# Will this change to a Trainium2 kernel pass its check?

The kernel runs 3 model parts in a row (eva02, sana, gemma270) on the 8 cores of one Trainium2 chip. It is written with Tile and Bass and kept as a source tree under src/, which a build step joins into one file. The check builds it, runs it in the instruction-level simulator with the race detector on, and compares the outputs with a reference. The source before the change passes.

## The change

~~~diff
--- a/src/common/env.py
+++ b/src/common/env.py
@@ -4,13 +4,12 @@
 from src.common.rowbias import RowBias
 from src.common.stream import Stream
 from src.common.vectors import Vectors
-NORMS = ("e_a", "e_a2", "e_m", "e_h", "e_p", "s_a", "s_m")
+NORMS = ("e_a", "e_m", "e_h", "e_p", "s_a", "s_m")
 class Env:
     def __init__(self, tc, arena, ins):
         self.tc, self.arena, self.ins, self.nc = tc, arena, ins, tc.nc
         self.lanes, self.stream, self.consts = Lanes(tc), Stream(tc, arena), Consts(tc, arena)
         e, s, g = (lambda n: ins["eva02_" + n]), (lambda n: ins["sana_" + n]), (lambda n: ins["gemma270_" + n])
-        self.vec_n = Vectors(tc, arena, "vec_n", 3392, [("e_" + n, e(n)) for n in ("g_a", "b_a", "b_q", "b_k", "b_v")])
         self.vec_a = Vectors(tc, arena, "vec_a", 1856, [("e_" + n, e(n)) for n in ("g_m", "b_m", "g_hid", "b_hid")]
                              + [("g_" + n, g(n)) for n in ("g_a", "g_a2", "g_m", "g_m2", "g_qn", "g_kn")] + [("g_" + n, g(n)[0, :]) for n in ("cos", "sin")])
         self.vec_b = Vectors(tc, arena, "vec_b", 2624, [("s_" + n, s(n)) for n in ("g_a", "b_a", "g_m", "b_m", "b_q", "b_mup")], overlap=True)
--- a/src/common/exchange.py
+++ b/src/common/exchange.py
@@ -8,6 +8,13 @@
         self.tc, self.cc, self.sem = tc, cc, dict(zip(NAMES, cc.sems))
     def gather(self, name, out, in_, pattern="R p f -> S p R f", block=False):
         self._broadcast(name, out, in_, block, repeat=pattern)
+    def gathers(self, *transfers, pattern="R p f -> S p R f"):
+        for name, out, in_ in transfers:
+            inc = self.cc.remote_dma_broadcast_einops(out, in_, remote_sem=self.sem[name], local_sem=self.sem["sent"], repeat=pattern)
+            self.cc.wait_inc(self.sem[name], inc, acquire=[out])
+    def left(self, *sources):
+        total = len(sources) * self.tc.nc.gpsimd.remote_dma_broadcast_local_sem_inc
+        self.cc.wait_inc(self.sem["sent"], total, acquire_for_writing=list(sources), block_collective=True)
     def swap(self, name, out, in_, pattern="R P S F -> S P R F", block=False):
         self._broadcast(name, out, in_, block, rearrange=pattern)
     def _broadcast(self, name, out, in_, block, **how):
@@ -42,7 +49,7 @@
                     self.cc.wait_inc(self.sem[name], total, acquire=[out])
                 yield core
 def buffers(t):
-    return [t[n][:] for n in ("b0", "b1", "b2", "b3", "own", "h2T_par", "stat_par", "part_in", "hT_s_par", "every", "h2T_s_par", "part_s_in", "x_in", "x2_all", "parts")]
+    return [t[n][:] for n in ("g0", "g1", "g2", "g3", "own", "h2T_par", "stat_par", "part_in", "hT_s_par", "every", "h2T_s_par", "part_s_in", "x_in", "x2_all", "parts")]
 def opened(tc, t, rows):
     return tc.collective(replica_groups=GROUPS, shared_outs=buffers(t) + [r[:, :] for r in rows], sems=len(NAMES))
 
--- a/src/eva02/attention.py
+++ b/src/eva02/attention.py
@@ -1,50 +1,55 @@
+from src.common.warm import spin
 from src.eva02.mixing import Mixing
 from src.eva02.own_norm import biases, gains
 from src.eva02.pairs import Pairs
 from src.eva02.project import K, Q, V, Projections
 from src.eva02.scores import Maxima
-from src.eva02.tables import tables
+from src.eva02.tables import expand, tables
 BEHIND = {1: [(4, 1)], 2: [(5, 0)], 3: [(5, 1), (6, 0)], 4: [(6, 1)], 5: [(7, 0)], 6: [(7, 1)]}
 SCORES = {1: (0, 1), 9: (9, 10), 10: (), 11: (11, 12), 12: (), 13: (13, 14), 14: (), 16: ()}
 PRODUCTS = {9: (8, 9), 10: (), 11: (10, 11), 12: (), 13: (12, 13), 14: (), 15: (14, 15), 16: ()}
 def projections(env, s, t, pr, mx):
-    pr.by_tokens((K, 0))
+    spin(env.nc, s, env.arena, 7, env.consts.ones, t["m_row"][:, 0:512], 6, [])
     a, b = tables(env, s, t)
+    pr.read[6], pr.read[7] = b[0:1], b[1:2]
+    for q in range(2):
+        for i in (K, Q):
+            pr.part((i, 0), q)
     pr.scale((K, 0), a)
-    pr.finish((Q, 0))
-    pr.read[1], pr.read[3] = b[0:1], b[1:2]
+    pr.scale((Q, 0))
+    pr.part((K, 1), 0)
     pr.turn((K, 0))
-    pr.scale((Q, 0))
-    pr.matmuls((K, 1), range(4))
+    pr.part((Q, 1), 0)
     pr.turn((Q, 0))
-    pr.finish((K, 1), range(4, 8))
-    env.stream.lift("start", s, s.pe, pr.last)
-    mx.pairs.read = {0: pr.read[1], 2: a}
+    mx.pairs.read = {2: a, 0: pr.read[0] + pr.read[1]}
     for u in ((K, 0), (Q, 0)):
         s.pe.wait(*pr.turned[u])
     mx.unit(0, 0, 2)
-    pr.scale((K, 1), b)
-    pr.matmuls((V, 0), range(4))
+    pr.part((K, 1), 1)
     mx.unit(1, 0, 0)
-    pr.finish((V, 0), range(4, 8))
+    pr.part((Q, 1), 1)
+    env.stream.lift("start", s, s.pe, pr.last)
+    pr.scale((K, 1), b, s.pool)
+    pr.scale((Q, 1), (), s.pool)
+    mx.unit(2, 0, 2)
+    pr.part((V, 0), 0)
+    pr.part((V, 0), 1)
     pr.turn((K, 1))
-    mx.unit(2, 0, 2)
-    pr.matmuls((Q, 1), range(4))
     mx.unit(3, 0, 0)
-    pr.finish((Q, 1), range(4, 8))
+    pr.part((V, 1), 0)
     s.pe.wait(*pr.turned[K, 1])
     mx.unit(0, 1, 2)
-    pr.scale((Q, 1))
-    pr.matmuls((V, 1), range(4))
+    pr.part((V, 1), 1)
     mx.unit(1, 1, 0)
     pr.turn((Q, 1))
     mx.unit(2, 1, 2)
     pr.values(0, 6)
     mx.unit(3, 1, 0)
-    pr.finish((V, 1), range(4, 8))
+    mx.pairs.read[1] = pr.read[2]
     mx.pairs.read[3] = pr.read[6] + pr.read[7]
 def run(env, s, t):
     pairs = Pairs(s)
+    expand(env, s, t)
     pr = Projections(env, s, t, gains(env, s, t, biases(env, s, t)))
     mx, mix = Maxima(env, s, t, pairs), Mixing(env, s, t, pairs)
     projections(env, s, t, pr, mx)
@@ -84,6 +89,6 @@
     s.hold(s.act, s.act.n, t["recip"])
     s.reads(env.consts.half, env.consts.first)
     lanes += [(s.pe, end), (s.act, s.act.n - 1)]
-    names = ("expand", "a0", "a1", "a2", "a3", "b0", "b1", "b2", "b3", "w_gain", "bias", "bias16", "raw", "trig", "turn", "qk", "val", "probs", "m_row", "max_part", "max_neg")
+    names = ("angles", "expand", "g0", "g1", "g2", "g3", "w_gain", "gain", "gain16", "bias", "bias16", "b_qkv", "raw", "trig", "turn", "qk", "val", "probs", "m_row", "max_part", "max_neg")
     s.hold_all(lanes, *(t[n] for n in names))
 
--- a/src/eva02/layer.py
+++ b/src/eva02/layer.py
@@ -3,9 +3,11 @@
     section, g = env.lanes.section, lambda n: env.ins["eva02_" + n]
     with section("e_norm") as s:
         own_norm.run(env, s, t, g)
-    ex.to_partner(*((f"h{i}", t[f"b{i}"][:], t[f"a{i}"][:]) for i in range(4)))
+    pieces = [t[f"xT{i}"][:].rearrange("p k c -> p (k c)") for i in range(4)]
+    ex.gathers(*((f"h{i}", t[f"g{i}"][:], pieces[i]) for i in range(4)))
     with section("e_attention") as s:
         attention.run(env, s, t)
+    ex.left(*pieces)
     ex.swap("mix", t["own"][:], t["mix"][:])
     env.stream.settle()
     with section("e_out") as s:
--- a/src/eva02/loads.py
+++ b/src/eva02/loads.py
@@ -1,7 +1,7 @@
 from src.common.stream import Load, by_rows
 from src.eva02.config import CHUNK, chunk
 def loads(g):
-    qkv = [part for i, n in enumerate(("w_q", "w_k", "w_v")) for part in by_rows(g(n), 0, 8, lambda v, i=i: v[:, i], step=8)]
+    qkv = [(lambda v, i=i: v[:, i], g(n)[:, :].rearrange("(p k) c -> p k c", k=8)) for i, n in enumerate(("w_q", "w_k", "w_v"))]
     out = [Load((3, 8, 128), qkv)]
     for a, b in ((0, 3), (3, 6), (6, 8)):
         out.append(Load((b - a, 1024), by_rows(g("w_o"), a, b)))
--- a/src/eva02/mixing.py
+++ b/src/eva02/mixing.py
@@ -1,4 +1,3 @@
-import concourse.bass as bass
 from src.common.ops import FN, MULT
 from src.eva02.config import SCALE, half
 ROWS = [slice(0, 64), slice(64, 128)]
@@ -6,7 +5,6 @@
 class Mixing:
     def __init__(self, env, s, t, pairs):
         self.s, self.t, self.nc, self.ar, self.c, self.pairs = s, t, env.nc, env.arena, env.consts, pairs
-        self.odd = env.nc.vector.partition_id() % 2
         self.at, self.exps, self.p_read, self.rec_read = {}, {}, {}, []
     def dots(self, n, pair=None):
         ch, r = divmod(n, 8)
@@ -52,9 +50,8 @@
             s.dve.wait(s.pe, ready)
             a = s.dve.sig(nc.vector.reciprocal(out=rec[:], in_=o[:, 512:1024]))
             s.dve.wait(s.dve, a)
-        odd = self.odd if ch == 0 else 1 - self.odd
-        out = t["mix"][:].rearrange("p (s two) c -> p two s c", two=2)[:, bass.ds(odd, 1)]
-        n = s.dve.sig(nc.vector.tensor_tensor(out=out, in0=o[:, 0:512].rearrange("p (o s c) -> p o s c", o=1, s=4), in1=rec[:].rearrange("p (o s c) -> p o s c", o=1, s=4), op=MULT))
+        by = lambda ap: ap.rearrange("p (s c) -> p s c", s=8)
+        n = s.dve.sig(nc.vector.tensor_tensor(out=t["mix"][:, :, ch * 64:ch * 64 + 64], in0=by(o[:, 0:512]), in1=by(rec[:]), op=MULT))
         self.rec_read = [(s.dve, n)]
         s.hold(s.dve, n, o, t["mix"], rec)
 
--- a/src/eva02/mlp_in.py
+++ b/src/eva02/mlp_in.py
@@ -7,7 +7,6 @@
 def open_residual(env, s, t):
     nc, ar, c = env.nc, env.arena, env.consts
     env.rows.wait(s)
-    s.pe.wait_dma(env.sem("x_own"), 16)
     env.vec_a.transpose(s, c.ident, 0, 3)
     env.vec_b.transpose(s, c.ident, 0, 2, lane=s.act)
     for cols, bank in OUT_PARTS:
--- a/src/eva02/own_norm.py
+++ b/src/eva02/own_norm.py
@@ -1,94 +1,80 @@
-import concourse.bass as bass
 from src.common.linear import accumulate
 from src.common.norm import RowNorm
 from src.common.ops import ADD, MULT
 from src.common.warm import spin
 from src.eva02.config import EPS, half
-from src.eva02.tables import expand
+SMALL = 5
 def loads(env, s, t, g):
     nc, c = env.nc, env.consts
-    x = lambda q, i: q.dma_start(out=t["x4"][:, i], in_=g("x")[i * 128:i * 128 + 128, :]).then_inc(env.sem(f"x{i}"), 16)
-    for i in range(4):
-        x((nc.sync, nc.scalar)[i % 2], i)
+    for i, queue in enumerate((nc.sync, nc.scalar)):
+        queue.dma_start(out=t["x_own"][:, half(i)], in_=g("x")[:, half(i)]).then_inc(env.sem(f"x{i}"), 16)
+    env.stream.pump(s, 1)
     c.load(nc.scalar)
+    small = lambda dst, src: nc.scalar.dma_start(out=dst, in_=src).then_inc(env.sem("small"), 16)
+    small(t["bias16"][:], g("b_a")[:].rearrange("(p k) -> p k", k=8))
+    small(t["gain16"][:], g("g_a")[:].rearrange("(p k) -> p k", k=8))
+    for i, n in enumerate("qkv"):
+        small(t["b_qkv"][:, i:i + 1], g(f"b_{n}")[:].unsqueeze(1))
     nc.scalar.preload_act_table_set("abs_reciprocal_sqrt_and_small")
-    env.vec_n.load(s, nc.scalar, False)
-    env.stream.pump(s, 1)
-    pid = nc.sync.partition_id()
     for i, n in enumerate(("cos", "sin")):
-        for part in range(2):
-            first = pid % 2 * 512 if part == 0 else 512 - pid % 2 * 512
-            src = g(n)[bass.ds(first, 512), :].rearrange("(t p) c -> p t c", p=128)
-            nc.sync.dma_start(out=t["angles"][:, i, part * 4:part * 4 + 4], in_=src).then_inc(env.sem(f"angles{i}"), 16)
-    nc.sync.dma_start(out=t["x_own"][:], in_=g("x")[bass.ds(pid // 2 * 128, 128), :]).then_inc(env.sem("x_own"), 16)
+        for u in range(2):
+            src = g(n)[u * 512:u * 512 + 512, :].rearrange("(m t) c -> t m c", t=64)
+            nc.sync.dma_start(out=t["angles"][u * 64:u * 64 + 64, i], in_=src).then_inc(env.sem(f"angles{i}"), 16)
     env.vec_a.load(s, nc.sync, True)
     env.rows.load(nc.sync)
     env.vec_b.load(s, nc.sync, False)
 def run(env, s, t, g):
-    nc, ar, c = env.nc, env.arena, env.consts
+    nc, ar, c, xh = env.nc, env.arena, env.consts, t["xh"]
+    zero = s.pool.sig(nc.gpsimd.memset(t["m_row"][:], 0.0))
+    s.hold(s.pool, s.pool.sig(nc.gpsimd.memset(t["parts"][:], 0.0)), t["parts"])
     loads(env, s, t, g)
     c.start(s)
-    norms, xh_read = {}, {}
-    def statistics(i):
-        norms[i] = RowNorm(env, s, ("e_a", "e_a2")[i % 2], EPS)
+    s.pe.wait(s.dve, s.dve.n)
+    spin(nc, s, ar, 6, c.ones, t["m_row"][:, 0:512], 8, [(s.pool, zero)])
+    norm = RowNorm(env, s, "e_a", EPS)
+    for i in range(2):
         s.dve.wait_dma(env.sem(f"x{i}"), 16)
-        for h in range(2):
-            norms[i].chunk(t["x4"][:, i, half(h)])
-        norms[i].finish()
-    def turn(i):
-        xh = t["xh"][:, i % 2]
-        if i > 1:
-            s.dve.wait(s.pe, xh_read[i - 2])
-        s.pe.wait(*norms[i].apply(xh, t["x4"][:, i]))
-        for k in range(8):
-            v = nc.tensor.transpose(ar.bank16(i)[:, k * 128:k * 128 + 128], xh[:, k * 128:k * 128 + 128], c.ident)
-        xh_read[i] = s.pe.sig(v)
-        s.act.wait(s.pe, xh_read[i])
-        a = s.act.sig(nc.scalar.copy(t[f"a{i}"][:].rearrange("p k c -> p (k c)"), ar.bank16(i)))
-        s.hold(s.act, a, t[f"a{i}"], *([ar.pairs[i // 2]] if i % 2 else []))
-    s.pool.sig(nc.gpsimd.memset(t["m_row"][:], 0.0))
-    s.hold(s.pool, s.pool.sig(nc.gpsimd.memset(t["parts"][:], 0.0)), t["parts"])
-    expand(env, s, t)
-    statistics(0)
-    statistics(1)
+        norm.chunk(t["x_own"][:, half(i)])
+    norm.finish()
     ready = c.cast(s)
     s.pe.wait(s.dve, ready)
-    warm = lambda n: spin(nc, s, ar, 6, c.ident, c.half[:].rearrange("p a b -> p (a b)"), n, [])
-    turn(0)
-    warm(4)
-    statistics(2)
-    turn(1)
-    env.vec_n.transpose(s, c.ident, ready, 7, lane=s.act)
-    warm(4)
-    statistics(3)
-    turn(2)
-    warm(2)
-    turn(3)
-    s.hold(s.act, env.vec_n.ready, ar.pairs[3])
+    s.pe.wait(*norm.apply(xh[:], t["x_own"][:]))
+    tiles = xh[:].rearrange("t (p k) -> t k p", k=8)
+    for q, lane in enumerate((s.dve, s.act)):
+        ps = ar.bank16(q)[:, 0:512].rearrange("p (k c) -> p k c", k=4)
+        for k in range(4):
+            v = nc.tensor.transpose(ps[:, k], tiles[:, 4 * q + k], c.ident)
+        lane.wait(s.pe, s.pe.sig(v))
+        for h in range(2):
+            dst, src = t[f"xT{2 * h + q}"], ps[:, :, h * 64:h * 64 + 64]
+            n = lane.sig(nc.scalar.copy(dst[:], src) if lane is s.act else nc.vector.tensor_copy(dst[:], src))
+            s.hold(lane, n, dst)
+        s.hold(lane, n, ar.pairs[0])
+    s.hold(s.pe, s.pe.n, ar.pairs[3])
     nc.scalar.preload_act_table_set("natural_log_exp_and_others")
-    s.uses(t["m_row"], t["x4"], t["xh"], t["x_own"], env.rows.tile, t["angles"])
+    s.uses(t["m_row"], t["x_own"], xh, env.rows.tile)
 def biases(env, s, t):
-    nc, ar, v, w = env.nc, env.arena, env.vec_n, env.stream.peek(0)
-    b16 = s.dve.sig(nc.vector.tensor_copy(t["bias16"][:], v.cols[:, 8:16]))
+    nc, ar, w = env.nc, env.arena, env.stream.peek(0)
     load, _ = env.stream.take(s)
-    s.pe.wait(s.dve, b16)
+    s.pe.wait_dma(env.sem("small"), 16 * SMALL)
     for i in range(3):
         x = accumulate(nc, s, ar.bank(6)[:, i:i + 1], [(w[:, i, k, :], t["bias16"][:, k:k + 1]) for k in range(8)])
     p = s.pe.sig(x)
     def add():
         s.dve.wait(s.pe, p)
-        s.act.wait(s.dve, s.dve.sig(nc.vector.tensor_tensor(out=t["bias"][:], in0=ar.bank(6)[:, 0:3], in1=v.cols[:, 16:19], op=ADD)))
+        s.act.wait(s.dve, s.dve.sig(nc.vector.tensor_tensor(out=t["bias"][:], in0=ar.bank(6)[:, 0:3], in1=t["b_qkv"][:], op=ADD)))
     return load, p, add
 def gains(env, s, t, bias):
-    nc, v, w, (load, p, add) = env.nc, env.vec_n, env.stream.peek(0), bias
+    nc, w, (load, p, add) = env.nc, env.stream.peek(0), bias
+    s.dve.wait_dma(env.sem("small"), 16 * SMALL)
+    s.dve.wait(s.dve, s.dve.sig(nc.vector.tensor_copy(t["gain"][:], t["gain16"][:])))
     s.dve.wait_dma(*env.stream.landed(0))
     counts = []
     for k in range(8):
-        counts.append(s.dve.sig(nc.vector.tensor_scalar(out=t["w_gain"][:, :, k, :], in0=w[:, :, k, :], scalar1=v.cols[:, k:k + 1], scalar2=None, op0=MULT)))
+        counts.append(s.dve.sig(nc.vector.tensor_scalar(out=t["w_gain"][:, :, k, :], in0=w[:, :, k, :], scalar1=t["gain"][:, k:k + 1], scalar2=None, op0=MULT)))
         if k == 4:
             add()
     env.stream.give(s, load, p)
     s.hold(s.dve, counts[-1], env.stream.slot(load))
-    s.reads(v.cols)
     return counts
 
--- a/src/eva02/plan.py
+++ b/src/eva02/plan.py
@@ -4,8 +4,7 @@
     "expand": ([128, 2, 8, 64], BF16, "work", 4096),
     "angles": ([128, 2, 8, 32], BF16, "work", 8192),
     "raw": ([128, 3, 1024], BF16, "work", 9216),
-    "x4": ([128, 4, 1024], BF16, "work", 15360),
-    "xh": ([128, 2, 1024], BF16, "work", 9216),
+    "xh": ([128, 1024], BF16, "work", 9216),
     "w_gain": ([128, 3, 8, 128], BF16, "work", 23552),
     "turn": ([128, 2, 2, 512], BF16, "work", 15360),
     "probs": ([128, 6, 2, 512], BF16, "work", 23552),
@@ -14,6 +13,9 @@
     "xh_m": ([128, 1024], BF16, "work", 37888),
     "bias": ([128, 3], F32, "work", 44032),
     "bias16": ([128, 8], BF16, "work", 44064),
+    "gain16": ([128, 8], BF16, "work", 44096),
+    "gain": ([128, 8], F32, "work", 44128),
+    "b_qkv": ([128, 3], BF16, "work", 44160),
     "x2": ([128, 1024], F32, "work", 0),
     "h2T": ([128, 8, 128], BF16, "land", 17664),
     "gate_b": ([128, 448], F32, "work", 4096),
@@ -39,5 +41,6 @@
     "max_neg": ([128, 2, 8], BF16, "cache", 28800),
     "b_gu": ([128, 2, 1344], BF16, "cache", 28928),
 }
-PLAN |= {f"{h}{i}": ([128, 8, 128], BF16, "cache", 8192 * n + 2048 * i) for n, h in enumerate("ab") for i in range(4)}
+PLAN |= {f"xT{i}": ([128, 4, 64], BF16, "work", 44224 + 512 * i) for i in range(4)}
+PLAN |= {f"g{i}": ([128, 8, 256], BF16, "cache", 4096 * i) for i in range(4)}
 
--- a/src/eva02/project.py
+++ b/src/eva02/project.py
@@ -1,7 +1,7 @@
 from src.common.ops import FN, MULT
 from src.eva02.config import half
 Q, K, V = 0, 1, 2
-BANK = {(K, 0): 0, (K, 1): 1, (Q, 0): 2, (V, 0): 3, (Q, 1): 2, (V, 1): 3}
+BANK = {(K, 0): 0, (Q, 0): 1, (K, 1): 2, (Q, 1): 3, (V, 0): 2, (V, 1): 3}
 TURN = {(K, 0): 6, (Q, 0): 7, (K, 1): 6, (Q, 1): 7}
 class Projections:
     def __init__(self, env, s, t, gained):
@@ -9,25 +9,16 @@
         self.nc, self.ar, self.c = env.nc, env.arena, env.consts
         self.raw, self.scaled, self.rotated, self.turned, self.read = {}, {}, {}, {}, {}
         self.w = t["w_gain"]
-    def _matmul(self, u, k, j, start, stop):
-        out = self.ar.bank(BANK[u])[:, j * 128:j * 128 + 128]
-        return self.nc.tensor.matmul(out, self.w[:, u[0], k, :], self.t[f"{'ab'[u[1]]}{j}"][:, k, :], start=start, stop=stop)
-    def matmuls(self, u, ks):
-        if ks[0] == 0:
-            for w in self.read.get(BANK[u], ()):
-                self.s.pe.wait(*w)
-        for k in ks:
-            for j in range(4):
-                v = self._matmul(u, k, j, k == 0 and j == 0, k == 7 and j == 3)
-        return v
-    def finish(self, u, ks=range(8)):
-        self._raw(u, self.matmuls(u, ks))
-    def by_tokens(self, u):
-        for j in range(4):
-            for k in range(8):
-                self.s.pe.wait(self.s.dve, self.gained[k])
-                v = self._matmul(u, k, j, j == 0 and k == 0, j == 3 and k == 7)
-        self._raw(u, v)
+    def part(self, u, q):
+        s, piece = self.s, self.t[f"g{2 * u[1] + q}"][:].rearrange("p r (k c) -> p r k c", k=4)
+        for w in self.read.get(BANK[u], ()) if q == 0 else ():
+            s.pe.wait(*w)
+        out = self.ar.bank(BANK[u]).rearrange("p (r c) -> p r c", r=8)
+        for k in range(4):
+            s.pe.wait(s.dve, self.gained[4 * q + k])
+            v = self.nc.tensor.matmul(out, self.w[:, u[0], 4 * q + k, :], piece[:, :, k], start=q == 0 and k == 0, stop=q == 1 and k == 3)
+        if q == 1:
+            self._raw(u, v)
     def _raw(self, u, last):
         nc, s, (i, ch) = self.nc, self.s, u
         self.last = s.pe.sig(last)
@@ -35,20 +26,21 @@
         out = self.t["raw"][:, i, half(ch)]
         self.raw[u] = s.act.sig(nc.scalar.activation(out=out, in_=self.ar.bank(BANK[u]), func=FN.Identity, bias=self.t["bias"][:, i:i + 1], scale=1.0))
         self.read[BANK[u]] = [(s.act, self.raw[u])]
-    def scale(self, u, ready=()):
-        nc, s, t, (i, ch), b = self.nc, self.s, self.t, u, len(self.scaled) % 2
+    def scale(self, u, ready=(), lane=None):
+        s, t, (i, ch), b = self.s, self.t, u, len(self.scaled) % 2
+        lane = lane or s.dve
         for x in ready:
-            s.dve.wait(*x)
-        s.dve.wait(s.act, self.raw[u])
+            lane.wait(*x)
+        lane.wait(s.act, self.raw[u])
         if b in self.rotated:
-            s.dve.wait(s.pe, self.rotated[b])
+            lane.wait(s.pe, self.rotated[b])
         raw = t["raw"][:, i, half(ch)].unsqueeze(1).to_broadcast([128, 2, 512])
-        self.scaled[u] = b, s.dve.sig(nc.vector.tensor_tensor(out=t["turn"][:, b], in0=raw, in1=t["trig"][:, :, half(ch)], op=MULT))
+        self.scaled[u] = b, lane, lane.sig(lane.eng.tensor_tensor(out=t["turn"][:, b], in0=raw, in1=t["trig"][:, :, half(ch)], op=MULT))
     def turn(self, u):
-        nc, s, (i, ch), bank, (b, ready) = self.nc, self.s, u, TURN[u], self.scaled[u]
+        nc, s, (i, ch), bank, (b, *ready) = self.nc, self.s, u, TURN[u], self.scaled[u]
         for w in self.read.get(bank, ()):
             s.pe.wait(*w)
-        s.pe.wait(s.dve, ready)
+        s.pe.wait(*ready)
         for j, m in enumerate((self.c.ident, self.c.rot)):
             v = nc.tensor.matmul(self.ar.bank(bank), m, self.t["turn"][:, b, j], start=j == 0, stop=j == 1)
         self.rotated[b] = s.pe.sig(v)
--- a/src/eva02/tables.py
+++ b/src/eva02/tables.py
@@ -5,20 +5,18 @@
         s.pool.wait_dma(env.sem(f"angles{i}"), 32)
         out = t["expand"][:, i].rearrange("p t (j two) -> p t j two", two=2)
         env.expanded.append(s.pool.sig(nc.gpsimd.tensor_copy(out, t["angles"][:, i].unsqueeze(3).to_broadcast([128, 8, 32, 2]))))
-    s.hold(s.pool, env.expanded[1], t["expand"])
-BANKS = ((4, 5), (1, 3))
+BANKS = ((4, 5), (6, 7))
 def tables(env, s, t):
-    nc, ar, c, out = env.nc, env.arena, env.consts, []
-    for ch in range(2):
-        got = []
-        for i, lane in enumerate((s.dve, s.act)):
+    nc, ar, c, out = env.nc, env.arena, env.consts, [[], []]
+    for i, lane in enumerate((s.dve, s.act)):
+        s.pe.wait(s.pool, env.expanded[i])
+        for ch in range(2):
             ps = ar.bank16(BANKS[ch][i])[:, 0:512]
             for k in range(4):
                 for h in range(2):
-                    v = nc.tensor.transpose(ps[h * 64:h * 64 + 64, k * 128:k * 128 + 128], t["expand"][:, i, 4 * ch + k, :], c.ident)
+                    v = nc.tensor.transpose(ps[h * 64:h * 64 + 64, k * 128:k * 128 + 128], t["expand"][:, i, 2 * k + ch, :], c.ident)
             lane.wait(s.pe, s.pe.sig(v))
             dst = t["trig"][:, i, half(ch)]
-            got.append((lane, lane.sig(nc.scalar.copy(dst, ps) if lane is s.act else nc.vector.tensor_copy(dst, ps))))
-        out.append(got)
+            out[ch].append((lane, lane.sig(nc.scalar.copy(dst, ps) if lane is s.act else nc.vector.tensor_copy(dst, ps))))
     return out
 
--- a/src/main.py
+++ b/src/main.py
@@ -4,7 +4,7 @@
 from src.common.env import Env
 ALL, PAIR = ("core_a", "core_b", "hbm"), "hbm"
 def input_shard_spec():
-    spec = {"eva02_x": (PAIR, None), "gemma270_w_down": (ALL, None)}
+    spec = {"eva02_x": (("hbm", "core_a", "core_b"), None), "gemma270_w_down": (ALL, None)}
     spec |= {f"eva02_w_{n}": (None, ALL) for n in "qkv"} | {f"eva02_b_{n}": (ALL,) for n in "qkv"}
     spec |= {n: (None, PAIR) for n in ("eva02_w_gate", "eva02_w_up", "sana_w_k", "sana_w_v", "sana_w_mup")}
     spec |= {n: (PAIR, None) for n in ("eva02_w_down", "sana_w_mdown")}
~~~

## Review

The change moves the EVA02 normalisation to one row block per core and gathers four pieces to all cores. Which files does src/ hold, so that memory plan, exchange and lane helpers can be located?

~~~text
$ wc -l src/*
     1 src/NAME
   206 src/build.py
    26 src/common/arena.py
    36 src/common/consts.py
    24 src/common/env.py
    47 src/common/exchange.py
    52 src/common/lanes.py
     9 src/common/linear.py
    29 src/common/norm.py
     6 src/common/ops.py
    15 src/common/outputs.py
    23 src/common/rowbias.py
    77 src/common/stream.py
    31 src/common/turn.py
    38 src/common/vectors.py
     7 src/common/warm.py
    88 src/eva02/attention.py
    12 src/eva02/config.py
    72 src/eva02/gate.py
    97 src/eva02/hidden.py
    23 src/eva02/layer.py
    14 src/eva02/loads.py
    59 src/eva02/mixing.py
    52 src/eva02/mlp_in.py
    93 src/eva02/own_norm.py
    12 src/eva02/pairs.py
    42 src/eva02/plan.py
    69 src/eva02/project.py
    41 src/eva02/scores.py
    23 src/eva02/tables.py
    70 src/gemma270/attend.py
    37 src/gemma270/cache.py
     6 src/gemma270/config.py
    30 src/gemma270/hand.py
    39 src/gemma270/layer.py
    32 src/gemma270/leave.py
    12 src/gemma270/loads.py
    75 src/gemma270/mlp.py
    26 src/gemma270/plan.py
    76 src/gemma270/project.py
    10 src/gemma270/rms.py
    17 src/main.py
    79 src/sana/attend.py
    14 src/sana/config.py
   113 src/sana/enter.py
    88 src/sana/layer.py
    15 src/sana/loads.py
    87 src/sana/mlp.py
    22 src/sana/plan.py
    62 src/schedule.py
  2234 total
~~~

The listing shows 2234 lines, with the EVA02 plan in src/eva02/plan.py (42 lines) and helpers in src/common. Which offsets does src/eva02/plan.py give every EVA02 tile, so that the new tiles at work 44096 to 46272 and cache 0 to 16384 can be checked for overlaps?

~~~text
$ cat -n src/eva02/plan.py | sed -n '1,42p'
1	from src.common.ops import BF16, F32
2	PLAN = {
3	    "trig": ([128, 2, 1024], BF16, "work", 0),
4	    "expand": ([128, 2, 8, 64], BF16, "work", 4096),
5	    "angles": ([128, 2, 8, 32], BF16, "work", 8192),
6	    "raw": ([128, 3, 1024], BF16, "work", 9216),
7	    "x4": ([128, 4, 1024], BF16, "work", 15360),
8	    "xh": ([128, 2, 1024], BF16, "work", 9216),
9	    "w_gain": ([128, 3, 8, 128], BF16, "work", 23552),
10	    "turn": ([128, 2, 2, 512], BF16, "work", 15360),
11	    "probs": ([128, 6, 2, 512], BF16, "work", 23552),
12	    "recip": ([128, 512], F32, "work", 35840),
13	    "x_own": ([128, 1024], BF16, "work", 39936),
14	    "xh_m": ([128, 1024], BF16, "work", 37888),
15	    "bias": ([128, 3], F32, "work", 44032),
16	    "bias16": ([128, 8], BF16, "work", 44064),
17	    "x2": ([128, 1024], F32, "work", 0),
18	    "h2T": ([128, 8, 128], BF16, "land", 17664),
19	    "gate_b": ([128, 448], F32, "work", 4096),
20	    "silu": ([128, 3, 448], BF16, "work", 6144),
21	    "b_kv": ([128, 2, 576], BF16, "work", 30720),
22	    "b_md": ([128, 1152], BF16, "work", 33024),
23	    "up_b": ([128, 448], F32, "work", 27520),
24	    "hid": ([128, 2, 1344], BF16, "work", 8832),
25	    "hidT": ([128, 2, 11, 128], BF16, "work", 14208),
26	    "y": ([128, 1152], BF16, "work", 19840),
27	    "part_out": ([128, 1024], BF16, "work", 37888),
28	    "stat": ([128, 2, 24], F32, "consts", 5952),
29	    "stat_all": ([128, 2, 2, 24], F32, "consts", 6144),
30	    "own": ([128, 8, 128], BF16, "land", 0),
31	    "h2T_par": ([128, 8, 128], BF16, "land", 2048),
32	    "part_in": ([128, 1024], BF16, "land", 4096),
33	    "stat_par": ([128, 2, 24], F32, "land", 6144),
34	    "val": ([128, 8, 128], BF16, "cache", 18432),
35	    "qk": ([128, 2, 1024], BF16, "cache", 20480),
36	    "m_row": ([128, 1024], BF16, "cache", 24576),
37	    "mix": ([128, 8, 128], BF16, "cache", 26624),
38	    "max_part": ([128, 8, 2, 2], F32, "cache", 28672),
39	    "max_neg": ([128, 2, 8], BF16, "cache", 28800),
40	    "b_gu": ([128, 2, 1344], BF16, "cache", 28928),
41	}
42	PLAN |= {f"{h}{i}": ([128, 8, 128], BF16, "cache", 8192 * n + 2048 * i) for n, h in enumerate("ab") for i in range(4)}
~~~

The listing names src/common/arena.py at 26 lines, beside the plan file. How large are the regions work, cache and land, and how are the tiles, banks and pairs of banks placed in them?

~~~text
$ cat -n src/common/arena.py | sed -n '1,26p'
1	from concourse import mybir
2	F32, BF16 = mybir.dt.float32, mybir.dt.bfloat16
3	SLOT, SLOTS = 7168, 14
4	SIZES = {"consts": 6784, "rows": 4480, "cache": 34816, "land": 19744, "work": 46272, "ring": SLOTS * SLOT}
5	REGIONS, TOTAL = {}, 0
6	for _name, _size in SIZES.items():
7	    REGIONS[_name] = (TOTAL, _size)
8	    TOTAL += _size
9	class Arena:
10	    def __init__(self, nc, ctx):
11	        self.nc, self.base = nc, -(-nc.sbuf_base // 64) * 64
12	        ctx.enter_context(nc.sbuf_tensor("arena", [128, TOTAL + 64], mybir.dt.uint8))
13	        self.pairs = [ctx.enter_context(nc.psum_tensor(f"pair{i}", [128, 1024], F32)) for i in range(4)]
14	    def place(self, name, shape, dtype, region, at):
15	        size = mybir.dt.size(dtype)
16	        for n in shape[1:]:
17	            size *= n
18	        start, length = REGIONS[region]
19	        assert at % 32 == 0 and at + size <= length, (name, region, at, size, length)
20	        return self.nc.alloc_sbuf_tensor_at(name, shape, dtype, offset=self.base + start + at)
21	    def place_all(self, plan):
22	        return {n: self.place(n, *p) for n, p in plan.items()}
23	    def bank(self, i):
24	        return self.pairs[i // 2][:, i % 2 * 512:i % 2 * 512 + 512]
25	    def bank16(self, i):
26	        return self.bank(i).bitcast(BF16)
~~~

The listing names src/common/lanes.py at 52 lines. How do sig, wait, hold, uses, reads, wait_dma and section work, and which lanes can a wait name?

~~~text
$ cat -n src/common/lanes.py | sed -n '1,52p'
1	from contextlib import contextmanager
2	class Lane:
3	    def __init__(self, eng, sem):
4	        self.eng, self.sem, self.n, self.seen = eng, sem, 0, {}
5	    def sig(self, inst):
6	        inst.then_inc(self.sem, 1)
7	        self.n += 1
8	        return self.n
9	    def wait(self, other, n):
10	        if n > self.seen.get(id(other), 0):
11	            self.seen[id(other)] = n
12	            self.eng.wait_ge(other.sem, n)
13	    def wait_dma(self, sem, n):
14	        self.eng.wait_ge(sem, n)
15	class Section:
16	    def __init__(self, nc, sems):
17	        self.pe, self.act, self.dve, self.pool = (
18	            Lane(e, s) for e, s in zip((nc.tensor, nc.scalar, nc.vector, nc.gpsimd), sems)
19	        )
20	        self.done, self.all, self.read, self.late, self.norm_read = {}, [], [], [], {}
21	    def hold(self, lane, n, *tensors):
22	        self.done.setdefault((lane.sem, n), []).extend(t[:] for t in tensors)
23	    def hold_all(self, waits, *tensors):
24	        for w in waits:
25	            self.hold(*w, *tensors)
26	    def uses(self, *tensors):
27	        self.all.extend(tensors)
28	    def reads(self, *tensors):
29	        self.read.extend(tensors)
30	    def close(self):
31	        first = max(self.pe.n - 1, 1)
32	        for tensor, given in self.late:
33	            if not given():
34	                self.hold(self.pe, first, tensor)
35	        self.hold(self.dve, 1, *self.read)
36	        lanes = [x for x in (self.pe, self.act, self.dve, self.pool) if x.n]
37	        for x in lanes:
38	            self.hold(x, x.n, *self.all)
39	        return self.done
40	class Lanes:
41	    def __init__(self, tc):
42	        self.tc = tc
43	        self.sets = [[tc.alloc_semaphore(f"{e}{i}") for e in ("pe", "act", "dve", "pool")] for i in range(2)]
44	        self.turn = 0
45	    @contextmanager
46	    def section(self, name):
47	        s = Section(self.tc.nc, self.sets[self.turn])
48	        self.turn ^= 1
49	        done = {}
50	        with self.tc.tile_critical(name=name, done=done):
51	            yield s
52	            done.update(s.close())
~~~

The listing names src/common/exchange.py at 47 lines. How do _broadcast and to_partner count the semaphores, in particular the local one named sent that the added method left waits on?

~~~text
$ cat -n src/common/exchange.py | sed -n '1,47p'
1	from concourse import mybir
2	from concourse.replica_groups import get_cc_xor_peer_info
3	from src.common.ops import GROUPS
4	NAMES = ("h0", "h1", "h2", "h3", "mix", "h_mlp", "stats", "part", "h_s", "states", "h2_s", "part_s", "tokens", "x2", "parts", "y0", "y1", "sent")
5	PAIR_INC = 16
6	class Exchange:
7	    def __init__(self, tc, cc):
8	        self.tc, self.cc, self.sem = tc, cc, dict(zip(NAMES, cc.sems))
9	    def gather(self, name, out, in_, pattern="R p f -> S p R f", block=False):
10	        self._broadcast(name, out, in_, block, repeat=pattern)
11	    def swap(self, name, out, in_, pattern="R P S F -> S P R F", block=False):
12	        self._broadcast(name, out, in_, block, rearrange=pattern)
13	    def _broadcast(self, name, out, in_, block, **how):
14	        inc = self.cc.remote_dma_broadcast_einops(out, in_, remote_sem=self.sem[name], local_sem=self.sem["sent"], **how)
15	        self.cc.wait_inc(self.sem["sent"], self.tc.nc.gpsimd.remote_dma_broadcast_local_sem_inc, acquire_for_writing=[in_], block_collective=True)
16	        self.cc.wait_inc(self.sem[name], inc, acquire=[out], block_collective=block)
17	    def _arms(self):
18	        for arm in self.tc.SwitchCoreId([mybir.EngineType.Pool]):
19	            core = arm.logical % 128
20	            yield core % 8, lambda x, arm=arm, core=core: get_cc_xor_peer_info(core, x, node_id_4=arm.node_id_4)
21	    def _send(self, name, out, in_, peer, **how):
22	        self.cc.remote_dma(out, in_, remote_sem=self.sem[name], pid=peer.peer_pid, routing_id=peer.peer_routing_id, dma_engine_mask=peer.peer_dma_mask, **how)
23	    def to_partner(self, *transfers):
24	        for _, route in self._arms():
25	            peer = route(1)
26	            for name, out, in_ in transfers:
27	                self._send(name, out, in_, peer, local_sem=self.sem["sent"])
28	            total = len(transfers) * bin(peer.peer_dma_mask).count("1")
29	            self.cc.wait_inc(self.sem["sent"], total, acquire_for_writing=[x[2] for x in transfers], block_collective=True)
30	        for name, out, _ in transfers:
31	            self.cc.wait_inc(self.sem[name], PAIR_INC, acquire=[out])
32	    def to_first(self, name, slot, in_):
33	        for rank, route in self._arms():
34	            if rank:
35	                self._send(name, slot(rank), in_, route(rank))
36	    def on_first(self, name, out, announce=True):
37	        for rank, route in self._arms():
38	            if rank == 0:
39	                core = route.__defaults__[1]
40	                total = sum(bin(get_cc_xor_peer_info(core + r, r).peer_dma_mask).count("1") for r in range(1, 8))
41	                if announce:
42	                    self.cc.wait_inc(self.sem[name], total, acquire=[out])
43	                yield core
44	def buffers(t):
45	    return [t[n][:] for n in ("b0", "b1", "b2", "b3", "own", "h2T_par", "stat_par", "part_in", "hT_s_par", "every", "h2T_s_par", "part_s_in", "x_in", "x2_all", "parts")]
46	def opened(tc, t, rows):
47	    return tc.collective(replica_groups=GROUPS, shared_outs=buffers(t) + [r[:, :] for r in rows], sems=len(NAMES))
~~~

The plan gives cache 18432 as val, so four g tiles of 4096 bytes end at 16384 below it; work is 46272 bytes and xT3 ends at 44224 plus 2048, exactly 46272. sent is waited per broadcast, and section semaphores alternate. One hazard is that the changed table banks (6, 7) hold the bias sums that add reads from bank 6. Which orders does tables.py set before those transposes?

~~~text
$ cat -n src/eva02/tables.py | sed -n '1,23p'
1	from src.eva02.config import half
2	def expand(env, s, t):
3	    nc, env.expanded = env.nc, []
4	    for i in range(2):
5	        s.pool.wait_dma(env.sem(f"angles{i}"), 32)
6	        out = t["expand"][:, i].rearrange("p t (j two) -> p t j two", two=2)
7	        env.expanded.append(s.pool.sig(nc.gpsimd.tensor_copy(out, t["angles"][:, i].unsqueeze(3).to_broadcast([128, 8, 32, 2]))))
8	    s.hold(s.pool, env.expanded[1], t["expand"])
9	BANKS = ((4, 5), (1, 3))
10	def tables(env, s, t):
11	    nc, ar, c, out = env.nc, env.arena, env.consts, []
12	    for ch in range(2):
13	        got = []
14	        for i, lane in enumerate((s.dve, s.act)):
15	            ps = ar.bank16(BANKS[ch][i])[:, 0:512]
16	            for k in range(4):
17	                for h in range(2):
18	                    v = nc.tensor.transpose(ps[h * 64:h * 64 + 64, k * 128:k * 128 + 128], t["expand"][:, i, 4 * ch + k, :], c.ident)
19	            lane.wait(s.pe, s.pe.sig(v))
20	            dst = t["trig"][:, i, half(ch)]
21	            got.append((lane, lane.sig(nc.scalar.copy(dst, ps) if lane is s.act else nc.vector.tensor_copy(dst, ps))))
22	        out.append(got)
23	    return out
~~~

Bank 6 may be overwritten by table transposes before the bias sums are read, and the spin added in attention.py runs just before them. Does spin in src/common/warm.py wait for or signal anything that orders the tensor engine behind the vector engine?

~~~text
$ cat -n src/common/warm.py | sed -n '1,7p'
1	def spin(nc, s, arena, bank, lhsT, rhs, n, ready):
2	    for w in ready:
3	        s.pe.wait(*w)
4	    width = rhs.shape[-1]
5	    for _ in range(n):
6	        v = nc.tensor.matmul(arena.bank(bank)[:, 0:width], lhsT, rhs, start=True, stop=True)
7	    return s.pe.sig(v)
~~~

The change rewrites biases and gains, which call the stream's take, give and peek. Which engine waits does src/common/stream.py emit in these, and does any make the tensor engine wait for the vector engine?

~~~text
$ cat -n src/common/stream.py | sed -n '1,77p'
1	from src.common.arena import BF16, SLOTS, SLOT
2	class Load:
3	    def __init__(self, shape, parts):
4	        self.shape, self.parts = shape, parts
5	class Stream:
6	    def __init__(self, tc, arena):
7	        self.nc, self.arena = tc.nc, arena
8	        self.filled = [tc.alloc_semaphore(f"filled{i}") for i in range(SLOTS)]
9	        self.level = [0] * SLOTS
10	        self.slots = [arena.place(f"slot{i}", [128, SLOT // 2], BF16, "ring", i * SLOT) for i in range(SLOTS)]
11	        self.fences, self.extras = {}, {}
12	        self.loads, self.issued, self.taken, self.credit, self.target = [], 0, 0, {}, {}
13	    def add(self, loads):
14	        self.loads += loads
15	    def fence(self, name):
16	        self.fences[name] = len(self.loads)
17	    def then(self, name, load):
18	        self.extras[name] = load
19	    def lift(self, name, s, lane, count):
20	        del self.fences[name]
21	        self.pump(s, after=(lane, count))
22	        if name in self.extras:
23	            self.extras[name](s)
24	    def slot(self, n):
25	        return self.slots[n % SLOTS]
26	    def view(self, n):
27	        shape = self.loads[n].shape
28	        size = 1
29	        for d in shape:
30	            size *= d
31	        flat = self.slot(n)[:, 0:size]
32	        if len(shape) == 1:
33	            return flat
34	        names = " ".join("abc"[:len(shape)])
35	        return flat.rearrange(f"p ({names}) -> p {names}", **dict(zip("abc", shape)))
36	    def pump(self, s, upto=None, after=None):
37	        if after:
38	            self.nc.sync.wait_ge(after[0].sem, after[1])
39	        while self.issued < min([upto or len(self.loads), len(self.loads), *self.fences.values()]):
40	            n = self.issued
41	            if n >= SLOTS:
42	                if n - SLOTS not in self.credit:
43	                    return
44	                lane, count = self.credit[n - SLOTS]
45	                if lane is not None:
46	                    self.nc.sync.wait_ge(lane.sem, count)
47	            view = self.view(n)
48	            for pick, src in self.loads[n].parts:
49	                self.nc.sync.dma_start(out=pick(view), in_=src).then_inc(self.filled[n % SLOTS], 16)
50	                self.level[n % SLOTS] += 16
51	            self.target[n] = self.level[n % SLOTS]
52	            s.hold(s.pe, max(s.pe.n, 1), self.slot(n))
53	            self.issued += 1
54	    def peek(self, n):
55	        return self.view(n)
56	    def landed(self, n):
57	        return self.filled[n % SLOTS], self.target[n]
58	    def take(self, s):
59	        n = self.taken
60	        self.taken += 1
61	        s.pe.wait_dma(self.filled[n % SLOTS], self.target[n])
62	        s.late.append((self.slot(n), lambda: n in self.credit))
63	        return n, self.view(n)
64	    def give(self, s, n, count):
65	        self.credit[n] = (s.pe, count)
66	        s.hold(s.pe, count, self.slot(n))
67	        self.pump(s)
68	    def settle(self):
69	        self.credit = {n: (None, 0) for n in self.credit}
70	def by_rows(src, k0, k1, pick=lambda v: v, cols=None, step=1):
71	    src = src[:, :] if cols is None else src[:, cols]
72	    out = []
73	    for k in range(k0, k1, step):
74	        n = min(step, k1 - k)
75	        part = src[k * 128:(k + n) * 128, :].rearrange("(k p) c -> p k c", k=n)
76	        out.append((lambda v, a=k - k0, b=k - k0 + n: pick(v)[:, a:b], part))
77	    return out
~~~

The diff shows biases and gains in pieces; src/eva02/own_norm.py has 93 lines. Which waits stand in the old biases and gains between the bias matmuls into bank 6, the vector add and the rest?

~~~text
$ cat -n src/eva02/own_norm.py | sed -n '30,93p'
30	    c.start(s)
31	    norms, xh_read = {}, {}
32	    def statistics(i):
33	        norms[i] = RowNorm(env, s, ("e_a", "e_a2")[i % 2], EPS)
34	        s.dve.wait_dma(env.sem(f"x{i}"), 16)
35	        for h in range(2):
36	            norms[i].chunk(t["x4"][:, i, half(h)])
37	        norms[i].finish()
38	    def turn(i):
39	        xh = t["xh"][:, i % 2]
40	        if i > 1:
41	            s.dve.wait(s.pe, xh_read[i - 2])
42	        s.pe.wait(*norms[i].apply(xh, t["x4"][:, i]))
43	        for k in range(8):
44	            v = nc.tensor.transpose(ar.bank16(i)[:, k * 128:k * 128 + 128], xh[:, k * 128:k * 128 + 128], c.ident)
45	        xh_read[i] = s.pe.sig(v)
46	        s.act.wait(s.pe, xh_read[i])
47	        a = s.act.sig(nc.scalar.copy(t[f"a{i}"][:].rearrange("p k c -> p (k c)"), ar.bank16(i)))
48	        s.hold(s.act, a, t[f"a{i}"], *([ar.pairs[i // 2]] if i % 2 else []))
49	    s.pool.sig(nc.gpsimd.memset(t["m_row"][:], 0.0))
50	    s.hold(s.pool, s.pool.sig(nc.gpsimd.memset(t["parts"][:], 0.0)), t["parts"])
51	    expand(env, s, t)
52	    statistics(0)
53	    statistics(1)
54	    ready = c.cast(s)
55	    s.pe.wait(s.dve, ready)
56	    warm = lambda n: spin(nc, s, ar, 6, c.ident, c.half[:].rearrange("p a b -> p (a b)"), n, [])
57	    turn(0)
58	    warm(4)
59	    statistics(2)
60	    turn(1)
61	    env.vec_n.transpose(s, c.ident, ready, 7, lane=s.act)
62	    warm(4)
63	    statistics(3)
64	    turn(2)
65	    warm(2)
66	    turn(3)
67	    s.hold(s.act, env.vec_n.ready, ar.pairs[3])
68	    nc.scalar.preload_act_table_set("natural_log_exp_and_others")
69	    s.uses(t["m_row"], t["x4"], t["xh"], t["x_own"], env.rows.tile, t["angles"])
70	def biases(env, s, t):
71	    nc, ar, v, w = env.nc, env.arena, env.vec_n, env.stream.peek(0)
72	    b16 = s.dve.sig(nc.vector.tensor_copy(t["bias16"][:], v.cols[:, 8:16]))
73	    load, _ = env.stream.take(s)
74	    s.pe.wait(s.dve, b16)
75	    for i in range(3):
76	        x = accumulate(nc, s, ar.bank(6)[:, i:i + 1], [(w[:, i, k, :], t["bias16"][:, k:k + 1]) for k in range(8)])
77	    p = s.pe.sig(x)
78	    def add():
79	        s.dve.wait(s.pe, p)
80	        s.act.wait(s.dve, s.dve.sig(nc.vector.tensor_tensor(out=t["bias"][:], in0=ar.bank(6)[:, 0:3], in1=v.cols[:, 16:19], op=ADD)))
81	    return load, p, add
82	def gains(env, s, t, bias):
83	    nc, v, w, (load, p, add) = env.nc, env.vec_n, env.stream.peek(0), bias
84	    s.dve.wait_dma(*env.stream.landed(0))
85	    counts = []
86	    for k in range(8):
87	        counts.append(s.dve.sig(nc.vector.tensor_scalar(out=t["w_gain"][:, :, k, :], in0=w[:, :, k, :], scalar1=v.cols[:, k:k + 1], scalar2=None, op0=MULT)))
88	        if k == 4:
89	            add()
90	    env.stream.give(s, load, p)
91	    s.hold(s.dve, counts[-1], env.stream.slot(load))
92	    s.reads(v.cols)
93	    return counts
~~~

The change alters the banks, the waits on read lists and the lanes in src/eva02/project.py, where turn is changed in part and values follows the hunk. Which waits guard the banks at turn and values, and where are read lists written?

~~~text
$ cat -n src/eva02/project.py | sed -n '1,69p'
1	from src.common.ops import FN, MULT
2	from src.eva02.config import half
3	Q, K, V = 0, 1, 2
4	BANK = {(K, 0): 0, (K, 1): 1, (Q, 0): 2, (V, 0): 3, (Q, 1): 2, (V, 1): 3}
5	TURN = {(K, 0): 6, (Q, 0): 7, (K, 1): 6, (Q, 1): 7}
6	class Projections:
7	    def __init__(self, env, s, t, gained):
8	        self.env, self.s, self.t, self.gained = env, s, t, gained
9	        self.nc, self.ar, self.c = env.nc, env.arena, env.consts
10	        self.raw, self.scaled, self.rotated, self.turned, self.read = {}, {}, {}, {}, {}
11	        self.w = t["w_gain"]
12	    def _matmul(self, u, k, j, start, stop):
13	        out = self.ar.bank(BANK[u])[:, j * 128:j * 128 + 128]
14	        return self.nc.tensor.matmul(out, self.w[:, u[0], k, :], self.t[f"{'ab'[u[1]]}{j}"][:, k, :], start=start, stop=stop)
15	    def matmuls(self, u, ks):
16	        if ks[0] == 0:
17	            for w in self.read.get(BANK[u], ()):
18	                self.s.pe.wait(*w)
19	        for k in ks:
20	            for j in range(4):
21	                v = self._matmul(u, k, j, k == 0 and j == 0, k == 7 and j == 3)
22	        return v
23	    def finish(self, u, ks=range(8)):
24	        self._raw(u, self.matmuls(u, ks))
25	    def by_tokens(self, u):
26	        for j in range(4):
27	            for k in range(8):
28	                self.s.pe.wait(self.s.dve, self.gained[k])
29	                v = self._matmul(u, k, j, j == 0 and k == 0, j == 3 and k == 7)
30	        self._raw(u, v)
31	    def _raw(self, u, last):
32	        nc, s, (i, ch) = self.nc, self.s, u
33	        self.last = s.pe.sig(last)
34	        s.act.wait(s.pe, self.last)
35	        out = self.t["raw"][:, i, half(ch)]
36	        self.raw[u] = s.act.sig(nc.scalar.activation(out=out, in_=self.ar.bank(BANK[u]), func=FN.Identity, bias=self.t["bias"][:, i:i + 1], scale=1.0))
37	        self.read[BANK[u]] = [(s.act, self.raw[u])]
38	    def scale(self, u, ready=()):
39	        nc, s, t, (i, ch), b = self.nc, self.s, self.t, u, len(self.scaled) % 2
40	        for x in ready:
41	            s.dve.wait(*x)
42	        s.dve.wait(s.act, self.raw[u])
43	        if b in self.rotated:
44	            s.dve.wait(s.pe, self.rotated[b])
45	        raw = t["raw"][:, i, half(ch)].unsqueeze(1).to_broadcast([128, 2, 512])
46	        self.scaled[u] = b, s.dve.sig(nc.vector.tensor_tensor(out=t["turn"][:, b], in0=raw, in1=t["trig"][:, :, half(ch)], op=MULT))
47	    def turn(self, u):
48	        nc, s, (i, ch), bank, (b, ready) = self.nc, self.s, u, TURN[u], self.scaled[u]
49	        for w in self.read.get(bank, ()):
50	            s.pe.wait(*w)
51	        s.pe.wait(s.dve, ready)
52	        for j, m in enumerate((self.c.ident, self.c.rot)):
53	            v = nc.tensor.matmul(self.ar.bank(bank), m, self.t["turn"][:, b, j], start=j == 0, stop=j == 1)
54	        self.rotated[b] = s.pe.sig(v)
55	        s.act.wait(s.pe, self.rotated[b])
56	        self.turned[u] = (s.act, s.act.sig(nc.scalar.copy(self.t["qk"][:, i, half(ch)], self.ar.bank(bank))))
57	        self.read[bank] = [self.turned[u]]
58	    def values(self, ch, bank):
59	        nc, s, t = self.nc, self.s, self.t
60	        s.pe.wait(s.act, self.raw[V, ch])
61	        for w in self.read.get(bank, ()):
62	            s.pe.wait(*w)
63	        for j in range(4):
64	            col = ch * 512 + j * 128
65	            v = nc.tensor.transpose(self.ar.bank16(bank)[:, j * 128:j * 128 + 128], t["raw"][:, V, col:col + 128], self.c.ident)
66	        p = s.pe.sig(v)
67	        s.act.wait(s.pe, p)
68	        out = t["val"][:, ch * 4:ch * 4 + 4].rearrange("p a b -> p (a b)")
69	        self.read[bank] = [(s.act, s.act.sig(nc.scalar.copy(out, self.ar.bank16(bank)[:, 0:512])))]
~~~

spin and tables set no wait of the tensor engine on the vector engine, and pump waits on the sync queue; in the old code the first to rewrite bank 6 after the bias sums, turn((K, 0)), stood after gained and scaled waits. biases calls accumulate from src/common/linear.py after waiting for the loads. Does accumulate add any wait between the tensor and vector engines that might order bank 6?

~~~text
$ cat -n src/common/linear.py | sed -n '1,9p'
1	def accumulate(nc, s, out, pairs, opened=False, ready=(), before=None):
2	    pairs = list(pairs)
3	    for k, (lhsT, rhs) in enumerate(pairs):
4	        if before and k in before:
5	            before[k]()
6	        for w in ready[k:k + 1]:
7	            s.pe.wait(*w)
8	        v = nc.tensor.matmul(out, lhsT, rhs, start=not opened and k == 0, stop=k == len(pairs) - 1)
9	    return v
~~~

Linear.py, warm.py and tables.py show no wait of the tensor engine on add: add's read of bank 6 columns 0 to 2 and the table transposes over them have no order found. The bank 6 hazard found no closing line in stream.py or the new project.py either. Does the check report that unordered write over the bias sums?

## Verdict

1. The change gives each core one row block, gathers four xT pieces into g0 to g3, and moves the tables ahead of the projections.
2. Memory: xT3 ends at work 44224 + 2048 = 46272, the region's size; the g tiles end at cache 16384, below val at 18432.
3. Counts: five small loads give 80. On sent, left executes the wait for four broadcasts before the mix swap sends.
4. Token order: r and 64 columns per chunk match the new angles and mix slices as far as read. K1 and Q1 scaled by the pool wait for raw, b and rotated.
5. Weighs most: biases puts its sums into bank 6, columns 0 to 2. The vector engine reads them in add, called after gain k == 4. Before, the tables used banks 4, 5, 1, 3 after by_tokens, which waited for gained[7], so bank 6 was rewritten only after add. Now spin (ready empty) and tables come first, with BANKS[1] = (6, 7). In biases, spin and tables the explicit waits of the tensor engine are for the loads and for the pool's expanded; none is for add. The first transpose to bank 6 overwrites bytes 0 to 255 of partitions 0 to 63, over the 12 bytes of the sums there. The gained waits in part come later.
6. Open: the detector's PSUM rule was not seen; a race report is likely.

Forecast: data race.

## The check

~~~text
tile_stack_eva02_sana_gemma270.py: 48 modules, 2065 lines
E   concourse.bass_interp.WorkerRaceCondition: Worker process crashed during simulation: 1 (exit code 1), 2 (exit code 1), 3 (exit code 1), 4 (exit code 1), 5 (exit code 1), 6 (exit code 1), 7 (exit code 1)
E   Worker 1 raised bass_rust.PsumBankConflict: PSUM bank conflict (core 0): PE WRITE(pair3) and the earlier DVE READ(pair3) both use PSUM bank 6, partitions 0-31, and nothing orders them: the earlier instruction is DVE instruction #21 and engine PE is only synchronized with DVE instructions through #14. Two engines may not access one 2048-byte PSUM bank within the same 32-partition quadrant at the same time, reads included and whether or not their bytes overlap (here partitions 0-127 on DVE and 0-63 on PE): the bank is one single-ported RAM per partition and the hardware does not arbitrate. On trn2 the NEFF runs to completion and NRT reports TRAINIUM_NC_ERROR_TYPE_PSUM_COLLISION (NRT_EXEC_COMPLETED_WITH_ERR, code 1004), a colliding read can return corrupted data and a colliding Activation or DVE write is mostly dropped; measured for every pairing of a PE write, an Activation read or write and a DVE read or write in one block, clean across quadrants and across banks. Order the two with a semaphore wait, or put them on different banks. (neuron-cc's scheduler fences such pairs, in a pa
E   Prior Instruction I-399 : DVE TensorTensor wait:S[DMAHOSTGEN0_88]>=16 out=[dt.float32@timed_kernel/bias_146_set:[[3, 128], [1, 3]]] in=[dt.float32@pair3_set:[[1024, 128], [1, 3]], dt.bfloat16@timed_kernel/b_qkv_150_set:[[3, 128], [1, 3]]] op=AluOpType.add  update:S[dve1]++1 layer=timed_kernel
E   Current Instruction I-421 :  PE Matmult out=[dt.bfloat16@pair3_set:[[2048, 64], [1, 128]]] in=[dt.bfloat16@timed_kernel/tables_b_109_set:[[384, 128], [1, 128]], dt.bfloat16@timed_kernel/expand_136_set+64:[[1024, 128], [1, 64]]] start_tensor_calc=True stop_tensor_calc=True is_transpose=True tile_size=(128, 64) tile_position=(0, 0)  layer=timed_kernel
E   Prior READ AP: PhysicalAccessPattern(ap=[[1024, 128], [1, 3]], offset=0, dtype=dt.float32, dynamic_ap_info=None, memref='pair3', memsetref='pair3_set', shape_register=None, bass_ap=None)
E   Current WRITE AP: PhysicalAccessPattern(ap=[[2048, 64], [1, 128]], offset=0, dtype=dt.bfloat16, dynamic_ap_info=None, memref='pair3', memsetref='pair3_set', shape_register=None, bass_ap=None)
E   Prior Instruction Traceback:
E     File "test_sim_stack_eva02_sana_gemma270.py", line 1161, in test_tile_stack_eva02_sana_gemma270
E       _rtest()
E     File "test_sim_stack_eva02_sana_gemma270.py", line 867, in test_tile_stack_eva02_sana_gemma270
E       _ret = tile_stack_eva02_sana_gemma270_kernel(tc, ins, outs)
E     File "src/main.py:17, in tile_stack_eva02_sana_gemma270_kernel
E       schedule__run(common_env__Env(tc, common_arena__Arena(tc.nc, ctx), ins), outs)
E     File "src/schedule.py:47, in schedule__run
E       sana_layer__enter_section(env, t, ex, eva02_layer__run(env, t, ex))
E     File "src/eva02/layer.py:9, in eva02_layer__run
E       eva02_attention__run(env, s, t)
E     File "src/eva02/attention.py:53, in eva02_attention__run
E       pr = eva02_project__Projections(env, s, t, eva02_own_norm__gains(env, s, t, eva02_own_norm__biases(env, s, t)))
E     File "src/eva02/own_norm.py:76, in eva02_own_norm__gains
E       add()
E     File "src/eva02/own_norm.py:65, in add
E       s.act.wait(s.dve, s.dve.sig(nc.vector.tensor_tensor(out=t["bias"][:], in0=ar.bank(6)[:, 0:3], in1=t["b_qkv"][:], op=common_ops__ADD)))
E   Current Instruction Traceback:
E     File "test_sim_stack_eva02_sana_gemma270.py", line 1161, in test_tile_stack_eva02_sana_gemma270
E       _rtest()
E     File "test_sim_stack_eva02_sana_gemma270.py", line 867, in test_tile_stack_eva02_sana_gemma270
E       _ret = tile_stack_eva02_sana_gemma270_kernel(tc, ins, outs)
E     File "src/main.py:17, in tile_stack_eva02_sana_gemma270_kernel
E       schedule__run(common_env__Env(tc, common_arena__Arena(tc.nc, ctx), ins), outs)
E     File "src/schedule.py:47, in schedule__run
E       sana_layer__enter_section(env, t, ex, eva02_layer__run(env, t, ex))
E     File "src/eva02/layer.py:9, in eva02_layer__run
E       eva02_attention__run(env, s, t)
E     File "src/eva02/attention.py:55, in eva02_attention__run
E       eva02_attention__projections(env, s, t, pr, mx)
E     File "src/eva02/attention.py:13, in eva02_attention__projections
E       a, b = eva02_tables__tables(env, s, t)
E     File "src/eva02/tables.py:17, in eva02_tables__tables
E       v = nc.tensor.transpose(ps[h * 64:h * 64 + 64, k * 128:k * 128 + 128], t["expand"][:, i, 2 * k + ch, :], c.ident)
E   (The other workers' errors are in this exception's `raised`, and on stderr.)
1 failed
~~~

## Finding the cause

The check reported a PSUM bank 6 conflict: the table transposes on the tensor engine follow vector instruction 14 only, while add is vector instruction 21. Which exact lines of the changed src/eva02/own_norm.py name bank 6 in biases and add, and where does add stand among the gain counts?

~~~text
$ cat -n src/eva02/own_norm.py | sed -n '27,80p'
27	    nc, ar, c, xh = env.nc, env.arena, env.consts, t["xh"]
28	    zero = s.pool.sig(nc.gpsimd.memset(t["m_row"][:], 0.0))
29	    s.hold(s.pool, s.pool.sig(nc.gpsimd.memset(t["parts"][:], 0.0)), t["parts"])
30	    loads(env, s, t, g)
31	    c.start(s)
32	    s.pe.wait(s.dve, s.dve.n)
33	    spin(nc, s, ar, 6, c.ones, t["m_row"][:, 0:512], 8, [(s.pool, zero)])
34	    norm = RowNorm(env, s, "e_a", EPS)
35	    for i in range(2):
36	        s.dve.wait_dma(env.sem(f"x{i}"), 16)
37	        norm.chunk(t["x_own"][:, half(i)])
38	    norm.finish()
39	    ready = c.cast(s)
40	    s.pe.wait(s.dve, ready)
41	    s.pe.wait(*norm.apply(xh[:], t["x_own"][:]))
42	    tiles = xh[:].rearrange("t (p k) -> t k p", k=8)
43	    for q, lane in enumerate((s.dve, s.act)):
44	        ps = ar.bank16(q)[:, 0:512].rearrange("p (k c) -> p k c", k=4)
45	        for k in range(4):
46	            v = nc.tensor.transpose(ps[:, k], tiles[:, 4 * q + k], c.ident)
47	        lane.wait(s.pe, s.pe.sig(v))
48	        for h in range(2):
49	            dst, src = t[f"xT{2 * h + q}"], ps[:, :, h * 64:h * 64 + 64]
50	            n = lane.sig(nc.scalar.copy(dst[:], src) if lane is s.act else nc.vector.tensor_copy(dst[:], src))
51	            s.hold(lane, n, dst)
52	        s.hold(lane, n, ar.pairs[0])
53	    s.hold(s.pe, s.pe.n, ar.pairs[3])
54	    nc.scalar.preload_act_table_set("natural_log_exp_and_others")
55	    s.uses(t["m_row"], t["x_own"], xh, env.rows.tile)
56	def biases(env, s, t):
57	    nc, ar, w = env.nc, env.arena, env.stream.peek(0)
58	    load, _ = env.stream.take(s)
59	    s.pe.wait_dma(env.sem("small"), 16 * SMALL)
60	    for i in range(3):
61	        x = accumulate(nc, s, ar.bank(6)[:, i:i + 1], [(w[:, i, k, :], t["bias16"][:, k:k + 1]) for k in range(8)])
62	    p = s.pe.sig(x)
63	    def add():
64	        s.dve.wait(s.pe, p)
65	        s.act.wait(s.dve, s.dve.sig(nc.vector.tensor_tensor(out=t["bias"][:], in0=ar.bank(6)[:, 0:3], in1=t["b_qkv"][:], op=ADD)))
66	    return load, p, add
67	def gains(env, s, t, bias):
68	    nc, w, (load, p, add) = env.nc, env.stream.peek(0), bias
69	    s.dve.wait_dma(env.sem("small"), 16 * SMALL)
70	    s.dve.wait(s.dve, s.dve.sig(nc.vector.tensor_copy(t["gain"][:], t["gain16"][:])))
71	    s.dve.wait_dma(*env.stream.landed(0))
72	    counts = []
73	    for k in range(8):
74	        counts.append(s.dve.sig(nc.vector.tensor_scalar(out=t["w_gain"][:, :, k, :], in0=w[:, :, k, :], scalar1=t["gain"][:, k:k + 1], scalar2=None, op0=MULT)))
75	        if k == 4:
76	            add()
77	    env.stream.give(s, load, p)
78	    s.hold(s.dve, counts[-1], env.stream.slot(load))
79	    return counts
~~~

A bank that nothing writes before the wait for gained[7] would free the bias sums from bank 6. Which lines of src/eva02 name PSUM banks or pairs, so that the first writers of banks 2 and 3 in the changed attention section show?

~~~text
$ grep -rnE 'bank\(|bank16\(|ar\.pairs|BANK|TURN|gained|spin\(|pr\.part\(' src/eva02
src/eva02/mixing.py:13:            self.nc.tensor.matmul(self.ar.pairs[self.at[n]][:, half(h)], qk[ROWS[h], 1, r * 128:r * 128 + 128], qk[ROWS[h], 0, half(ch)], start=True, stop=False)
src/eva02/mixing.py:20:            v = nc.tensor.matmul(self.ar.pairs[pair][:, half(h)], self.c.first[ROWS[h], :], t["m_row"][ROWS[h], c5], start=False, stop=True)
src/eva02/mixing.py:25:        a = s.act.sig(nc.scalar.activation(out=t["probs"][:, slot].rearrange("p h c -> p (h c)"), in_=self.ar.pairs[pair][:, :], func=FN.Exp, scale=SCALE))
src/eva02/mixing.py:35:                v = nc.tensor.matmul(self.ar.pairs[out_pair][ROWS[h], b * 512:b * 512 + 512], lhs, t["probs"][:, slot, h, :], start=r == 0, stop=r == 7)
src/eva02/mixing.py:40:        o = self.ar.pairs[out_pair]
src/eva02/tables.py:8:BANKS = ((4, 5), (6, 7))
src/eva02/tables.py:14:            ps = ar.bank16(BANKS[ch][i])[:, 0:512]
src/eva02/project.py:4:BANK = {(K, 0): 0, (Q, 0): 1, (K, 1): 2, (Q, 1): 3, (V, 0): 2, (V, 1): 3}
src/eva02/project.py:5:TURN = {(K, 0): 6, (Q, 0): 7, (K, 1): 6, (Q, 1): 7}
src/eva02/project.py:7:    def __init__(self, env, s, t, gained):
src/eva02/project.py:8:        self.env, self.s, self.t, self.gained = env, s, t, gained
src/eva02/project.py:14:        for w in self.read.get(BANK[u], ()) if q == 0 else ():
src/eva02/project.py:16:        out = self.ar.bank(BANK[u]).rearrange("p (r c) -> p r c", r=8)
src/eva02/project.py:18:            s.pe.wait(s.dve, self.gained[4 * q + k])
src/eva02/project.py:27:        self.raw[u] = s.act.sig(nc.scalar.activation(out=out, in_=self.ar.bank(BANK[u]), func=FN.Identity, bias=self.t["bias"][:, i:i + 1], scale=1.0))
src/eva02/project.py:28:        self.read[BANK[u]] = [(s.act, self.raw[u])]
src/eva02/project.py:40:        nc, s, (i, ch), bank, (b, *ready) = self.nc, self.s, u, TURN[u], self.scaled[u]
src/eva02/project.py:45:            v = nc.tensor.matmul(self.ar.bank(bank), m, self.t["turn"][:, b, j], start=j == 0, stop=j == 1)
src/eva02/project.py:48:        self.turned[u] = (s.act, s.act.sig(nc.scalar.copy(self.t["qk"][:, i, half(ch)], self.ar.bank(bank))))
src/eva02/project.py:57:            v = nc.tensor.transpose(self.ar.bank16(bank)[:, j * 128:j * 128 + 128], t["raw"][:, V, col:col + 128], self.c.ident)
src/eva02/project.py:61:        self.read[bank] = [(s.act, s.act.sig(nc.scalar.copy(out, self.ar.bank16(bank)[:, 0:512])))]
src/eva02/gate.py:12:    s.act.sig(nc.scalar.copy(t["x2"][:, 896:1024], ar.bank(2)[:, 0:128]))
src/eva02/gate.py:13:    a = s.act.sig(nc.scalar.copy(t["x2"][:, 0:896], ar.pairs[0][:, 0:896]))
src/eva02/gate.py:14:    s.hold(s.act, a, t["x2"], ar.pairs[0], ar.pairs[1])
src/eva02/gate.py:23:        banks = [ar.bank(2 * pair + i)[:, 0:z - a] for i in range(2)]
src/eva02/gate.py:64:        s.hold_all(readers, ar.pairs[pair])
src/eva02/gate.py:66:        s.hold_all(read[3], ar.pairs[1])
src/eva02/attention.py:12:    spin(env.nc, s, env.arena, 7, env.consts.ones, t["m_row"][:, 0:512], 6, [])
src/eva02/attention.py:17:            pr.part((i, 0), q)
src/eva02/attention.py:20:    pr.part((K, 1), 0)
src/eva02/attention.py:22:    pr.part((Q, 1), 0)
src/eva02/attention.py:28:    pr.part((K, 1), 1)
src/eva02/attention.py:30:    pr.part((Q, 1), 1)
src/eva02/attention.py:35:    pr.part((V, 0), 0)
src/eva02/attention.py:36:    pr.part((V, 0), 1)
src/eva02/attention.py:39:    pr.part((V, 1), 0)
src/eva02/attention.py:42:    pr.part((V, 1), 1)
src/eva02/scores.py:8:        qk, banks = self.t["qk"], self.ar.pairs[pair]
src/eva02/scores.py:16:        n = s.dve.sig(self.nc.vector.tensor_reduce(out=self.t["max_part"][:, i, half], in_=self.ar.pairs[pair][:].rearrange("p (h c) -> p h c", h=2), axis=X, op=MAX, negate=True))
src/eva02/scores.py:30:        ps = self.ar.bank(2 * pair)
(61 lines in all)
~~~

The traceback puts tables at line 13 of the changed src/eva02/attention.py, ahead of the parts. In which order do the parts of K and Q use banks there?

~~~text
$ cat -n src/eva02/attention.py | sed -n '8,66p'
8	BEHIND = {1: [(4, 1)], 2: [(5, 0)], 3: [(5, 1), (6, 0)], 4: [(6, 1)], 5: [(7, 0)], 6: [(7, 1)]}
9	SCORES = {1: (0, 1), 9: (9, 10), 10: (), 11: (11, 12), 12: (), 13: (13, 14), 14: (), 16: ()}
10	PRODUCTS = {9: (8, 9), 10: (), 11: (10, 11), 12: (), 13: (12, 13), 14: (), 15: (14, 15), 16: ()}
11	def projections(env, s, t, pr, mx):
12	    spin(env.nc, s, env.arena, 7, env.consts.ones, t["m_row"][:, 0:512], 6, [])
13	    a, b = tables(env, s, t)
14	    pr.read[6], pr.read[7] = b[0:1], b[1:2]
15	    for q in range(2):
16	        for i in (K, Q):
17	            pr.part((i, 0), q)
18	    pr.scale((K, 0), a)
19	    pr.scale((Q, 0))
20	    pr.part((K, 1), 0)
21	    pr.turn((K, 0))
22	    pr.part((Q, 1), 0)
23	    pr.turn((Q, 0))
24	    mx.pairs.read = {2: a, 0: pr.read[0] + pr.read[1]}
25	    for u in ((K, 0), (Q, 0)):
26	        s.pe.wait(*pr.turned[u])
27	    mx.unit(0, 0, 2)
28	    pr.part((K, 1), 1)
29	    mx.unit(1, 0, 0)
30	    pr.part((Q, 1), 1)
31	    env.stream.lift("start", s, s.pe, pr.last)
32	    pr.scale((K, 1), b, s.pool)
33	    pr.scale((Q, 1), (), s.pool)
34	    mx.unit(2, 0, 2)
35	    pr.part((V, 0), 0)
36	    pr.part((V, 0), 1)
37	    pr.turn((K, 1))
38	    mx.unit(3, 0, 0)
39	    pr.part((V, 1), 0)
40	    s.pe.wait(*pr.turned[K, 1])
41	    mx.unit(0, 1, 2)
42	    pr.part((V, 1), 1)
43	    mx.unit(1, 1, 0)
44	    pr.turn((Q, 1))
45	    mx.unit(2, 1, 2)
46	    pr.values(0, 6)
47	    mx.unit(3, 1, 0)
48	    mx.pairs.read[1] = pr.read[2]
49	    mx.pairs.read[3] = pr.read[6] + pr.read[7]
50	def run(env, s, t):
51	    pairs = Pairs(s)
52	    expand(env, s, t)
53	    pr = Projections(env, s, t, gains(env, s, t, biases(env, s, t)))
54	    mx, mix = Maxima(env, s, t, pairs), Mixing(env, s, t, pairs)
55	    projections(env, s, t, pr, mx)
56	    mx.prepare(0)
57	    mix.dots(0, 2)
58	    ahead = pairs.free(3)
59	    s.pe.wait(*pr.turned[Q, 1])
60	    p = mx.scores(4, 0, ahead)
61	    pr.values(1, 3)
62	    rows = mx.rows(0, 1)
63	    pairs.read[1] = rows + pr.read[3]
64	    mix.dots(1, 0)
65	    mx.reduce(4, 0, ahead, p)
66	    pairs.rotate((1, 0, 3))
~~~

The choice of another bank rests on the waits inside part. What are the exact lines of part, BANK and the read lists in the changed src/eva02/project.py?

~~~text
$ cat -n src/eva02/project.py | sed -n '1,50p'
1	from src.common.ops import FN, MULT
2	from src.eva02.config import half
3	Q, K, V = 0, 1, 2
4	BANK = {(K, 0): 0, (Q, 0): 1, (K, 1): 2, (Q, 1): 3, (V, 0): 2, (V, 1): 3}
5	TURN = {(K, 0): 6, (Q, 0): 7, (K, 1): 6, (Q, 1): 7}
6	class Projections:
7	    def __init__(self, env, s, t, gained):
8	        self.env, self.s, self.t, self.gained = env, s, t, gained
9	        self.nc, self.ar, self.c = env.nc, env.arena, env.consts
10	        self.raw, self.scaled, self.rotated, self.turned, self.read = {}, {}, {}, {}, {}
11	        self.w = t["w_gain"]
12	    def part(self, u, q):
13	        s, piece = self.s, self.t[f"g{2 * u[1] + q}"][:].rearrange("p r (k c) -> p r k c", k=4)
14	        for w in self.read.get(BANK[u], ()) if q == 0 else ():
15	            s.pe.wait(*w)
16	        out = self.ar.bank(BANK[u]).rearrange("p (r c) -> p r c", r=8)
17	        for k in range(4):
18	            s.pe.wait(s.dve, self.gained[4 * q + k])
19	            v = self.nc.tensor.matmul(out, self.w[:, u[0], 4 * q + k, :], piece[:, :, k], start=q == 0 and k == 0, stop=q == 1 and k == 3)
20	        if q == 1:
21	            self._raw(u, v)
22	    def _raw(self, u, last):
23	        nc, s, (i, ch) = self.nc, self.s, u
24	        self.last = s.pe.sig(last)
25	        s.act.wait(s.pe, self.last)
26	        out = self.t["raw"][:, i, half(ch)]
27	        self.raw[u] = s.act.sig(nc.scalar.activation(out=out, in_=self.ar.bank(BANK[u]), func=FN.Identity, bias=self.t["bias"][:, i:i + 1], scale=1.0))
28	        self.read[BANK[u]] = [(s.act, self.raw[u])]
29	    def scale(self, u, ready=(), lane=None):
30	        s, t, (i, ch), b = self.s, self.t, u, len(self.scaled) % 2
31	        lane = lane or s.dve
32	        for x in ready:
33	            lane.wait(*x)
34	        lane.wait(s.act, self.raw[u])
35	        if b in self.rotated:
36	            lane.wait(s.pe, self.rotated[b])
37	        raw = t["raw"][:, i, half(ch)].unsqueeze(1).to_broadcast([128, 2, 512])
38	        self.scaled[u] = b, lane, lane.sig(lane.eng.tensor_tensor(out=t["turn"][:, b], in0=raw, in1=t["trig"][:, :, half(ch)], op=MULT))
39	    def turn(self, u):
40	        nc, s, (i, ch), bank, (b, *ready) = self.nc, self.s, u, TURN[u], self.scaled[u]
41	        for w in self.read.get(bank, ()):
42	            s.pe.wait(*w)
43	        s.pe.wait(*ready)
44	        for j, m in enumerate((self.c.ident, self.c.rot)):
45	            v = nc.tensor.matmul(self.ar.bank(bank), m, self.t["turn"][:, b, j], start=j == 0, stop=j == 1)
46	        self.rotated[b] = s.pe.sig(v)
47	        s.act.wait(s.pe, self.rotated[b])
48	        self.turned[u] = (s.act, s.act.sig(nc.scalar.copy(self.t["qk"][:, i, half(ch)], self.ar.bank(bank))))
49	        self.read[bank] = [self.turned[u]]
50	    def values(self, ch, bank):
~~~

The lines show K1's first part entering bank 2 and Q1's first part entering bank 3 after part((K, 0), 1) has waited for gained[7], which the vector engine signals after add at k == 4. Among the calls listed up to there, none writes bank 3. Does the kernel pass with the bias sums in bank 3?

The message names PSUM bank 6: the tensor engine writes pair3 in tables.py line 17 while add (own_norm.py line 65), vector instruction 21, reads the bias sums there, and the tensor engine is synchronized only through 14. biases puts the sums in bank 6 at line 61; add waits for p, but nothing before the table transposes makes the tensor engine wait for add. The change set BANKS to ((4, 5), (6, 7)) and put tables at attention.py line 13 ahead of the parts, whose gained[7] wait follows add. Formerly by_tokens waited for gained[7] before tables, and bank 6 was first rewritten by turn. Bank 3 is first rewritten by part((Q, 1), 0) at line 22, after gained[7].

~~~diff
--- a/src/eva02/own_norm.py
+++ b/src/eva02/own_norm.py
@@ -58,11 +58,11 @@
     load, _ = env.stream.take(s)
     s.pe.wait_dma(env.sem("small"), 16 * SMALL)
     for i in range(3):
-        x = accumulate(nc, s, ar.bank(6)[:, i:i + 1], [(w[:, i, k, :], t["bias16"][:, k:k + 1]) for k in range(8)])
+        x = accumulate(nc, s, ar.bank(3)[:, i:i + 1], [(w[:, i, k, :], t["bias16"][:, k:k + 1]) for k in range(8)])
     p = s.pe.sig(x)
     def add():
         s.dve.wait(s.pe, p)
-        s.act.wait(s.dve, s.dve.sig(nc.vector.tensor_tensor(out=t["bias"][:], in0=ar.bank(6)[:, 0:3], in1=t["b_qkv"][:], op=ADD)))
+        s.act.wait(s.dve, s.dve.sig(nc.vector.tensor_tensor(out=t["bias"][:], in0=ar.bank(3)[:, 0:3], in1=t["b_qkv"][:], op=ADD)))
     return load, p, add
 def gains(env, s, t, bias):
     nc, w, (load, p, add) = env.nc, env.stream.peek(0), bias
~~~

The conflict on bank 6 should be gone, since the sums then lie in bank 3 and its next writer follows gained[7]. The kernel likely passes; a further fault later in the run stays possible, as the first run stopped before it could show.

~~~text
tile_stack_eva02_sana_gemma270.py: 48 modules, 2065 lines
Relative error of output 0 in the simulator: 4.933e-03
Relative error of output 1 in the simulator: 4.373e-03
Relative error of output 2 in the simulator: 5.830e-03
1 passed
~~~

The fix was run again with one part left out at a time (lines of the changed kernel):
- src/eva02/own_norm.py:61: needed; without it: E   concourse.bass_interp.WorkerFailure: Worker process crashed during simulation: 1 (exit code 1), 2 (exit code 1), 3 (exit code 1), 4 (exit code 1), 5 (exit code 1), 6 (exit code 1), 7 (exit code 1)
- src/eva02/own_norm.py:65: needed; without it: E   concourse.bass_interp.WorkerRaceCondition: Worker process crashed during simulation: 1 (exit code 1), 2 (exit code 1), 3 (exit code 1), 4 (exit code 1), 5 (exit code 1), 6 (exit code 1), 7 (exit c

## Why

In src/eva02/own_norm.py as changed, biases puts its sums into PSUM bank 6 and add reads them on the vector engine. The change gave tables.py the banks (6, 7) for chunk 1 and put tables ahead of the parts that wait for gained. Its transposes wrote bank 6 with no wait for add: the check raised PsumBankConflict, with PE synchronized only through DVE instruction 14 while add's read was 21. With the sums in bank 3, first rewritten by part((Q, 1), 0) after the wait for gained[7], which is signalled after add, the kernel passed. No run separates the new table banks from the earlier place of tables.

Before the change and in the version that passed, the tensor engine rewrote the sums' bank after waiting for gained[7]; in the change as first checked, before that wait.

Read before the verdict: src/eva02/plan.py:1-42, src/common/arena.py:1-26, src/common/lanes.py:1-52, src/common/exchange.py:1-47, src/eva02/tables.py:1-23, src/common/warm.py:1-7, src/common/stream.py:1-77, src/eva02/own_norm.py:30-93, src/eva02/project.py:1-69, src/common/linear.py:1-9.
